# Will this change to a Trainium2 kernel pass its check?

The kernel runs 3 model parts in a row (unet, mamba780, pythia1b) on the 8 cores of one Trainium2 chip. It is written with Tile and Bass and kept as a source tree under src/, which a build step joins into one file. The check builds it, runs it in the instruction-level simulator with the race detector on, and compares the outputs with a reference. The source before the change passes.

## The change

~~~diff
--- a/src/common/consts.py
+++ b/src/common/consts.py
@@ -12,10 +12,10 @@
     ("nsel", "const", 3168, (96, 6), BF),
     ("pswap", "const", 3200, (128, 128), F32),
     ("dtap", "const", 5184, (128, 5, 4, 128), BF),
-    ("ga", "act", 33408, (128, 128), F32),
-    ("gb", "act", 33920, (128, 128), F32),
-    ("rsel", "act", 34432, (10, 3), BF),
-    ("gind", "act", 37504, (4, 128), F32),
+    ("rsel", "const", 1184, (10, 3), BF),
+    ("ga", "late", 10752, (128, 128), F32),
+    ("gb", "late", 11264, (128, 128), F32),
+    ("gind", "late", 11776, (4, 128), F32),
 ]
 NEG = -(2.0**100)
 def diagonal(nc, t, width, fill, shift=0):
@@ -65,5 +65,8 @@
     by_half = s.headsel[:].rearrange("h a (b e) -> h a b e", b=2)
     g.affine_select(out=by_half, in_=by_half, compare_op=OP.not_equal, fill=1.0, base=0, pattern=[[-2, 3], [-1, 2], [0, 64]], channel_multiplier=1)
     g.memset(s.dtrow[:], 0.0)
+    for t in (s.k0, s.k1, s.ks):
+        g.memset(t[64:65, :], 1.0)
+    g.memset(s.vaug[:, :, :, 64:65], 1.0)
     g.memset(s.vrow_p[:], 0.0)
 
--- a/src/common/exchange.py
+++ b/src/common/exchange.py
@@ -1,23 +1,25 @@
 from contextlib import contextmanager
 from src.common.types import GROUP
+LOCAL = 2
 @contextmanager
 def opened(k, outs, pieces):
-    with k.tc.collective(replica_groups=GROUP, shared_outs=outs, sems=pieces + 1) as cc:
+    with k.tc.collective(replica_groups=GROUP, shared_outs=outs, sems=pieces + LOCAL) as cc:
         yield cc
-def gather(k, cc, moves):
-    incs = [cc.remote_dma_broadcast_einops(out, in_, remote_sem=cc.sems[n], repeat=pattern, sizes=sizes, local_sem=cc.sems[-1])
-            for n, (out, in_, pattern, sizes) in enumerate(moves)]
-    finish(k, cc, moves, incs)
-def scatter(k, cc, moves):
-    incs = [cc.remote_dma_broadcast_einops(out, in_, remote_sem=cc.sems[n], rearrange=pattern, sizes=sizes, local_sem=cc.sems[-1])
-            for n, (out, in_, pattern, sizes) in enumerate(moves)]
-    finish(k, cc, moves, incs)
-def finish(k, cc, moves, incs):
+def exchange(k, cc, moves, form):
+    left, incs = k.nc.gpsimd.remote_dma_broadcast_local_sem_inc, []
+    for n, (out, in_, pattern, sizes) in enumerate(moves):
+        mine = cc.sems[n % LOCAL - LOCAL]
+        if n >= LOCAL:
+            cc.wait_inc(mine, left, acquire_for_writing=[moves[n - LOCAL][1]], block_collective=True)
+        incs.append(cc.remote_dma_broadcast_einops(out, in_, remote_sem=cc.sems[n], sizes=sizes, local_sem=mine, **{form: pattern}))
+    for n in range(max(0, len(moves) - LOCAL), len(moves)):
+        cc.wait_inc(cc.sems[n % LOCAL - LOCAL], left, acquire_for_writing=[moves[n][1]], block_collective=True)
     for n, inc in enumerate(incs):
         cc.wait_inc(cc.sems[n], inc, acquire=[moves[n][0]])
-    sources = list({id(m[1].tensor): m[1] for m in moves}.values())
-    cc.wait_inc(cc.sems[-1], k.nc.gpsimd.remote_dma_broadcast_local_sem_inc * len(moves), acquire_for_writing=[m[1] for m in moves] if len(sources) < len(moves) else sources,
-                block_collective=True)
+def gather(k, cc, moves):
+    exchange(k, cc, moves, "repeat")
+def scatter(k, cc, moves):
+    exchange(k, cc, moves, "rearrange")
 def channels(pieces, a, b, cols):
     rows = [a[32 * r : 32 * r + 32, 0:cols] for r in range(4)] + [b[:, 0:cols]]
     return [(pieces[r][:, :, 0:cols], rows[r], "R (p c) f -> S (R p) c f", dict(c=2, p=16)) for r in range(5)]
--- a/src/unet/attention.py
+++ b/src/unet/attention.py
@@ -3,20 +3,17 @@
 from src.common.vectors import head
 from src.unet.config import V_OWN
 from src.unet.intake import pieces
-MAX, NORM, COPY = {"s": 0, 0: 2, 1: 8}, {"s": 6, 0: 12, 1: 15}, {0: 14, 1: 17}
-ROW, EXP = {"s": 1, 0: 7, 1: 13}, {"s": (4, 5, 6, 7), 0: (9, 10, 12, 13), 1: (15, 16, 17, 18)}
-S1, TURN, S2 = {"s": (1, 2), 0: (5, 6, 10, 13), 1: (16, 17, 23, 24)}, {"s": 4, 0: 14, 1: 26}, {"s": (8, 9, 11, 12), 0: (18, 19, 21, 22), 1: (27, 28, 30, 31)}
-PV, XP = {"s": 15, 0: 25, 1: 32}, {"s": 20, 0: 29, 1: 33}
-PV_BANK, XP_BANK = {"s": 4, 0: 5, 1: 4}, {"s": 7, 0: 6, 1: 7}
 NT = {"s": 2, 0: 4, 1: 4}
 SLOT = {"s": 2, 0: 0, 1: 1}
+S1, TURN = {"s": (1, 2), 0: (4, 5, 10, 12), 1: (13, 15, 21, 23)}, {"s": 3, 0: 14, 1: 26}
+S2, PV, BACK = {"s": (6, 7, 8, 11), 0: (17, 18, 19, 22), 1: (27, 28, 29, 31)}, {"s": 20, 0: 25, 1: 32}, {"s": 24, 0: 30, 1: 33}
+BANK2 = {"s": (2, 3, 7, 2), 0: (3, 7, 2, 3), 1: (7, 2, 3, 7)}
+BANKP = {"s": 4, 0: 5, 1: 4}
+ROW, EXP = {"s": 1, 0: 7, 1: 14}, {"s": (2, 3, 4, 6), 0: (9, 10, 11, 12), 1: (15, 16, 17, 18)}
+MAX, NORM, COPY = {"s": (1, 2), 0: (3, 4, 5, 6), 1: (7, 8, 11, 12)}, {"s": 10, 0: 14, 1: 17}, {0: 15, 1: 18}
 class Heads:
     def __init__(self, s):
-        own = [slice(0, 64), slice(64, 128)]
-        self.q = {"s": s.qs[:], 0: s.qo[own[0]], 1: s.qo[own[1]]}
-        self.k = {"s": s.ks[:], 0: s.ko[own[0]], 1: s.ko[own[1]]}
-        self.row = {"s": s.negrow[0:1, 0, :], 0: s.negrow[0:1, 1, :], 1: s.negrow[64:65, 0, :]}
-        self.one = {"s": s.ones[0:1, :], 0: s.ones[0:1, :], 1: s.ones[64:65, :]}
+        self.q, self.k = {"s": s.qs, 0: s.q0, 1: s.q1}, {"s": s.ks, 0: s.k0, 1: s.k1}
         self.pt = {"s": s.pt0, 0: s.pt1, 1: s.pt0}
         self.tok = {"s": s.mixtoks, 0: s.mixtok0, 1: s.mixtok1}
         self.mix = {"s": s.mixs, 0: s.mix0, 1: s.mix1}
@@ -25,82 +22,76 @@
     x = pieces(k, "a")
     def first(h, tt, free):
         t.wait_ge(k.dve, free)
-        t.matmul(k.bank(tt % 2), lhsT=hd.q[h][:, 128 * tt : 128 * tt + 128], rhs=hd.k[h], start=True, stop=True).then_inc(k.pe, 1)
-    def values(pair):
-        for tt in (2 * pair, 2 * pair + 1):
-            for c in range(10):
-                m = t.matmul(k.bank(4 + pair, 128, 192, 192 * (tt % 2)), lhsT=x[c % 5][:, c // 5, 128 * tt : 128 * tt + 128], rhs=s.wqkv[:, c, V_OWN : V_OWN + 192],
-                             start=c == 0, stop=c == 9)
-        m.then_inc(k.pe, 1)
+        t.matmul(k.bank(tt % 2), lhsT=hd.q[h][0:64, 128 * tt : 128 * tt + 128], rhs=hd.k[h][0:64], start=True, stop=True).then_inc(k.pe, 1)
+    def values(tt):
+        for c in range(10):
+            m = t.matmul(k.bank(4 + tt // 2, 128, 192, 192 * (tt % 2)), lhsT=x[c % 5][:, c // 5, 128 * tt : 128 * tt + 128], rhs=s.wqkv[:, c, V_OWN : V_OWN + 192],
+                         start=c == 0, stop=c == 9)
+        if tt % 2:
+            m.then_inc(k.pe, 1)
     def turn(h):
-        t.wait_ge(k.dve, MAX[h] + NT[h])
+        t.wait_ge(k.dve, MAX[h][-1])
         for tt in range(NT[h]):
             m = t.matmul(k.bank(6, 1, 128, 128 * tt), lhsT=s.negm[:, 4 * SLOT[h] + tt : 4 * SLOT[h] + tt + 1], rhs=s.ident[:], start=True, stop=True)
         m.then_inc(k.pe, 1)
     def second(h, rt, free):
-        n = 128 * NT[h]
         t.wait_ge(k.act, free)
-        t.matmul(k.bank(2 + rt % 2, 128, n), lhsT=hd.k[h][:, 128 * rt : 128 * rt + 128], rhs=hd.q[h][:, 0:n], start=True, stop=False)
-        t.matmul(k.bank(2 + rt % 2, 128, n), lhsT=hd.one[h], rhs=hd.row[h][:, 0:n], start=False, stop=True).then_inc(k.pe, 1)
+        t.matmul(k.bank(BANK2[h][rt], 128, 128 * NT[h]), lhsT=hd.k[h][:, 128 * rt : 128 * rt + 128], rhs=hd.q[h][:], start=True, stop=True).then_inc(k.pe, 1)
     def mix(h):
         t.wait_ge(k.act, EXP[h][3])
         for tt in range(NT[h]):
             for rt in range(4):
-                m = t.matmul(k.bank(PV_BANK[h], 128, 65, 66 * tt), lhsT=hd.pt[h][:, rt, 128 * tt : 128 * tt + 128], rhs=s.vaug[:, rt, SLOT[h], 0:65], start=rt == 0, stop=rt == 3)
+                m = t.matmul(k.bank(BANKP[h], 128, 65, 66 * tt), lhsT=hd.pt[h][:, rt, 128 * tt : 128 * tt + 128], rhs=s.vaug[:, rt, SLOT[h], 0:65], start=rt == 0, stop=rt == 3)
         m.then_inc(k.pe, 1)
     def back(h):
-        t.wait_ge(k.dve, NORM[h] + 2)
+        t.wait_ge(k.dve, NORM[h])
         for tt in range(NT[h]):
-            m = t.matmul(k.bank(XP_BANK[h], 64, 128, 128 * tt), lhsT=hd.tok[h][:, tt, :], rhs=s.ident[:], start=True, stop=True)
+            m = t.matmul(k.bank(BANKP[h], 64, 128, 128 * tt), lhsT=hd.tok[h][:, tt, :], rhs=s.ident[:], start=True, stop=True)
         m.then_inc(k.pe, 1)
-    first("s", 0, 0), first("s", 1, 0), values(0), turn("s")
-    first(0, 0, 1), first(0, 1, 2), values(1)
-    second("s", 0, ROW["s"] + 1), second("s", 1, ROW["s"] + 1), first(0, 2, 3), second("s", 2, 4), second("s", 3, 5), first(0, 3, 4)
-    turn(0), mix("s"), first(1, 0, 5), first(1, 1, 6)
-    second(0, 0, ROW[0] + 1), second(0, 1, ROW[0] + 1), back("s"), second(0, 2, 9), second(0, 3, 10), first(1, 2, 9), first(1, 3, 10)
-    mix(0), turn(1)
-    second(1, 0, ROW[1] + 1), second(1, 1, ROW[1] + 1), back(0), second(1, 2, 15), second(1, 3, 16)
-    mix(1), back(1)
+    first("s", 0, 0), first("s", 1, 0), values(0), turn("s"), first(0, 0, 1), first(0, 1, 2)
+    second("s", 0, 1), second("s", 1, 1), second("s", 2, 1), values(1), first(0, 2, 3), second("s", 3, 2), first(0, 3, 4)
+    values(2), first(1, 0, 5), turn(0), first(1, 1, 6), values(3)
+    second(0, 0, 7), second(0, 1, 7), second(0, 2, 7), mix("s"), first(1, 2, 7), second(0, 3, 9), first(1, 3, 8), back("s")
+    mix(0), turn(1), second(1, 0, 14), second(1, 1, 14), second(1, 2, 14), back(0), second(1, 3, 15), mix(1), back(1)
 def scalar_engine(k, hd):
     s, a = k.s, k.nc.scalar
-    def values(pair, pe):
+    def values(half, pe):
         a.wait_ge(k.pe, pe)
-        a.copy(s.vaug[:, 2 * pair : 2 * pair + 2, :, 0:64], k.bank(4 + pair, 128, 384).rearrange("p (t h e) -> p t h e", t=2, h=3)).then_inc(k.act, 1)
+        a.copy(s.vaug[:, 2 * half : 2 * half + 2, :, 0:64], k.bank(4 + half, 128, 384).rearrange("p (t h e) -> p t h e", t=2, h=3)).then_inc(k.act, 1)
     def row(h):
         a.wait_ge(k.pe, TURN[h])
-        a.copy(hd.row[h][:, 0 : 128 * NT[h]], k.bank(6, 1, 128 * NT[h])).then_inc(k.act, 1)
-    def exps(h, rts):
+        a.copy(hd.q[h][64:65, :], k.bank(6, 1, 128 * NT[h])).then_inc(k.act, 1)
+    def exps(h, *rts):
         for rt in rts:
             a.wait_ge(k.pe, S2[h][rt])
-            a.activation(hd.pt[h][:, rt, 0 : 128 * NT[h]], k.bank(2 + rt % 2, 128, 128 * NT[h]), FN.Exp, scale=0.125).then_inc(k.act, 1)
-    values(0, 3), row("s"), values(1, 7), exps("s", range(4)), row(0), exps(0, (0, 1))
-    a.wait_ge(k.pe, XP["s"])
-    a.activation(s.mixs[:], k.bank(7, 64, 256), FN.Identity, bias=head(s, "bv_sh")[0:64]).then_inc(k.act, 1)
-    exps(0, (2, 3)), row(1), exps(1, range(4))
+            a.activation(hd.pt[h][:, rt, 0 : 128 * NT[h]], k.bank(BANK2[h][rt], 128, 128 * NT[h]), FN.Exp, scale=0.125).then_inc(k.act, 1)
+    row("s"), exps("s", 0, 1, 2), values(0, 9), exps("s", 3), row(0), values(1, 16), exps(0, 0, 1, 2, 3)
+    a.wait_ge(k.pe, BACK["s"])
+    a.activation(s.mixs[:], k.bank(4, 64, 256), FN.Identity, bias=head(s, "bv_sh")[0:64]).then_inc(k.act, 1)
+    row(1), exps(1, 0, 1, 2, 3)
 def vector_engine(k, hd):
     s, v = k.s, k.nc.vector
-    def maxima(h):
-        for tt in range(NT[h]):
+    def maxima(h, *tts):
+        for tt in tts:
             v.wait_ge(k.pe, S1[h][tt])
             v.reduce_max(s.negm[:, 4 * SLOT[h] + tt : 4 * SLOT[h] + tt + 1], k.bank(tt % 2), axis=X, negate=True).then_inc(k.dve, 1)
     def norm(h):
         n = NT[h]
-        o, rec = k.bank(PV_BANK[h], 128, 66 * n).rearrange("p (t e) -> p t e", e=66), s.rec[:, 4 * SLOT[h] : 4 * SLOT[h] + n]
+        o, rec = k.bank(BANKP[h], 128, 66 * n).rearrange("p (t e) -> p t e", e=66), s.rec[:, 4 * SLOT[h] : 4 * SLOT[h] + n]
         v.wait_ge(k.pe, PV[h])
         v.reciprocal(rec, o[:, :, 64]).then_inc(k.dve, 1)
-        v.wait_ge(k.dve, NORM[h] + 1)
+        v.wait_ge(k.dve, NORM[h] - 1)
         v.tensor_tensor(hd.tok[h][:], o[:, :, 0:64], rec.unsqueeze(2).broadcast_to([128, n, 64]), OP.mult).then_inc(k.dve, 1)
     def copy(h):
-        v.wait_ge(k.pe, XP[h])
-        v.tensor_scalar(hd.mix[h][:], k.bank(XP_BANK[h], 64), head(s, "bv_own")[64 * h : 64 * h + 64], None, OP.add).then_inc(k.dve, 1)
-    maxima("s"), maxima(0), norm("s"), maxima(1), norm(0), copy(0), norm(1), copy(1)
+        v.wait_ge(k.pe, BACK[h])
+        v.tensor_scalar(hd.mix[h][:], k.bank(BANKP[h], 64), head(s, "bv_own")[64 * h : 64 * h + 64], None, OP.add).then_inc(k.dve, 1)
+    maxima("s", 0, 1), maxima(0, 0, 1, 2, 3), maxima(1, 0, 1), norm("s"), maxima(1, 2, 3), norm(0), copy(0), norm(1), copy(1)
 def attend(k, loads):
     s = k.s
     hd = Heads(s)
-    k.nc.gpsimd.memset(s.vaug[:, :, :, 64:65], 1.0)
     with exchange.opened(k, [s.mixs_all[:], s.mix0_all[:], s.mix1_all[:]], 3) as cc:
-        every = [s.qs[:], s.qo[:], s.ks[:], s.ko[:], s.negm[:], s.negrow[:], s.vaug[:], s.pt0[:], s.pt1[:], s.mixtoks[:], s.mixtok0[:], s.mixtok1[:], s.ones[:], s.ident[:], s.rec[:], s.vu[:]]
-        done = {(k.pe, 7): [*(p[:] for p in pieces(k, "a")), s.wqkv[:]], (k.pe, 33): every, (k.act, 11): [s.mixs[:]], (k.act, 18): every,
+        every = [*(x[:] for x in (*hd.q.values(), *hd.k.values(), *hd.tok.values(), s.pt0, s.pt1, s.negm, s.vaug, s.ident, s.rec, s.vu))]
+        done = {(k.pe, 16): [*(p[:] for p in pieces(k, "a")), s.wqkv[:]], (k.pe, 33): every, (k.act, 13): [s.mixs[:]], (k.act, 18): every,
                 (k.dve, 15): [s.mix0[:]], (k.dve, 18): [s.mix1[:], *every, *k.whole(0, 2, 4, 5, 6, 7)]}
         with k.tc.tile_critical(name="unet_attention", done=done):
             stream.issue(k, done, loads, [(k.pe, 3)])
--- a/src/unet/plan.py
+++ b/src/unet/plan.py
@@ -22,13 +22,14 @@
     ("qtmp", "act", 30976, (64, 256), F32),
     ("nrm", "act", 32000, (128, 32), F32),
     ("xt", "act", 32128, (128, 4, 160), BF),
-    ("qo", "act", 33408, (128, 512), BF),
-    ("ko", "act", 34432, (128, 512), BF),
-    ("ks", "act", 35456, (64, 512), BF),
-    ("qs", "act", 36480, (64, 256), BF),
-    ("negm", "act", 36992, (128, 12), BF),
-    ("rec", "act", 37024, (128, 12), F32),
-    ("negrow", "act", 37120, (128, 2, 512), BF),
+    ("q0", "act", 33408, (65, 512), BF),
+    ("q1", "act", 34432, (65, 512), BF),
+    ("qs", "act", 35456, (65, 256), BF),
+    ("k0", "act", 35968, (65, 512), BF),
+    ("k1", "act", 36992, (65, 512), BF),
+    ("ks", "act", 38016, (65, 512), BF),
+    ("negm", "act", 39040, (128, 12), BF),
+    ("rec", "act", 39072, (128, 12), F32),
     ("vaug", "act", 39168, (128, 4, 3, 66), BF),
     ("y0a", "act", 33408, (128, 512), BF),
     ("y0b", "act", 34432, (32, 512), BF),
--- a/src/unet/qkv.py
+++ b/src/unet/qkv.py
@@ -7,8 +7,8 @@
     nc, s = k.nc, k.s
     v, a = nc.vector, nc.scalar
     h = pieces(k, "a")
-    done = {(k.pe, 3): [*(p[:] for p in h), s.wqkv[:], *k.whole(0, 2)], (k.act, 2): [s.ks[:], s.ko[:], s.vu[:], *k.whole(0)],
-            (k.dve, 3): [s.qs[:], s.qo[:], s.qtmp[:], s.hsel[:], s.vu[:], *k.whole(0, 2)]}
+    done = {(k.pe, 3): [*(p[:] for p in h), s.wqkv[:], *k.whole(0, 2)], (k.act, 3): [s.ks[:], s.k0[:], s.k1[:], s.vu[:], *k.whole(0)],
+            (k.dve, 4): [s.qs[:], s.q0[:], s.q1[:], s.qtmp[:], s.hsel[:], s.vu[:], *k.whole(0, 2)]}
     with k.tc.tile_critical(name="unet_qkv", done=done):
         stream.issue(k, done, loads, [(k.pe, 1)])
         for r, piece in enumerate(h):
@@ -18,13 +18,17 @@
                 if r == 4:
                     m.then_inc(k.pe, 1)
         a.wait_ge(k.pe, 1)
-        a.activation(s.ks[:], k.bank(0)[64:128], FN.Identity, bias=head(s, "bk_sh")[0:64]).then_inc(k.act, 1)
+        a.activation(s.ks[0:64], k.bank(0)[64:128], FN.Identity, bias=head(s, "bk_sh")[0:64]).then_inc(k.act, 1)
         a.wait_ge(k.pe, 2)
-        a.activation(s.ko[:], k.bank(1), FN.Identity, bias=head(s, "bk_own")).then_inc(k.act, 1)
+        for n, dst in enumerate((s.k0, s.k1)):
+            rows = slice(64 * n, 64 * n + 64)
+            a.activation(dst[0:64], k.bank(1)[rows], FN.Identity, bias=head(s, "bk_own")[rows]).then_inc(k.act, 1)
         v.wait_ge(k.pe, 1)
         v.tensor_scalar(s.qtmp[:], k.bank(0, 64, 256, 256), s.hsel[0:64, 1:2], head(s, "bq_sh")[0:64], OP.mult, OP.add).then_inc(k.dve, 1)
         v.wait_ge(k.dve, 1)
-        v.scalar_tensor_tensor(s.qs[:], k.bank(0, 64, 256), s.hsel[0:64, 0:1], s.qtmp[:], OP.mult, OP.add).then_inc(k.dve, 1)
+        v.scalar_tensor_tensor(s.qs[0:64], k.bank(0, 64, 256), s.hsel[0:64, 0:1], s.qtmp[:], OP.mult, OP.add).then_inc(k.dve, 1)
         v.wait_ge(k.pe, 3)
-        v.tensor_scalar(s.qo[:], k.bank(2), head(s, "bq_own"), None, OP.add).then_inc(k.dve, 1)
+        for n, dst in enumerate((s.q0, s.q1)):
+            rows = slice(64 * n, 64 * n + 64)
+            v.tensor_scalar(dst[0:64], k.bank(2)[rows], head(s, "bq_own")[rows], None, OP.add).then_inc(k.dve, 1)
 
~~~

## Review

The change moves tiles in two layout tables, rewrites the exchange waits and reorders the attention engines. Which files does src/ hold, so that the users of these tables can be located?

~~~text
$ wc -l src/*
    1 src/NAME
  206 src/build.py
   33 src/common/arena.py
   68 src/common/consts.py
   23 src/common/exchange.py
   41 src/common/groupnorm.py
   26 src/common/kit.py
   15 src/common/stream.py
    8 src/common/types.py
   77 src/common/vectors.py
   45 src/loads.py
   27 src/main.py
   11 src/mamba/config.py
   41 src/mamba/intake.py
   55 src/mamba/output.py
   52 src/mamba/plan.py
   92 src/mamba/project.py
   60 src/mamba/ssd.py
   27 src/mamba/steps.py
   64 src/mamba/tail.py
   19 src/pythia/cache.py
    8 src/pythia/config.py
   94 src/pythia/heads.py
   51 src/pythia/intake.py
   35 src/pythia/output.py
   42 src/pythia/plan.py
   59 src/schedule.py
  110 src/unet/attention.py
    5 src/unet/config.py
   71 src/unet/conv.py
   38 src/unet/intake.py
   44 src/unet/plan.py
   48 src/unet/proj.py
   29 src/unet/qkv.py
 1625 total
~~~

The list shows src/common/arena.py with 33 lines, not yet opened. How does it turn a region name and an offset into an address, and does it check overlaps?

~~~text
$ cat -n src/common/arena.py | sed -n '1,33p'
1	from types import SimpleNamespace
2	from src.common.types import BF, F32, P
3	TOTAL = 212480
4	ZONES = {
5	    "w_unet": (0, 34560),
6	    "w_mamba": (34560, 36256),
7	    "w_pythia": (70816, 77824),
8	    "late": (148640, 12288),
9	    "const": (160928, 10752),
10	    "act": (171680, 40800),
11	}
12	SIZE = {BF: 2, F32: 4}
13	def width(shape, dtype):
14	    n = SIZE[dtype]
15	    for d in shape[1:]:
16	        n *= d
17	    return n
18	def place(nc, plans):
19	    nc.alloc_sbuf_tensor("slab_head", [P, 8], F32)
20	    base = nc.sbuf_base + (-nc.sbuf_base) % 128
21	    nc.alloc_sbuf_tensor("slab", [P, (TOTAL + 128) // 4], F32)
22	    s = SimpleNamespace()
23	    for name, zone, offset, shape, dtype in (row for plan in plans for row in plan):
24	        start, size = ZONES[zone]
25	        assert offset % 32 == 0 and offset + width(shape, dtype) <= size, (name, offset, width(shape, dtype), size)
26	        setattr(s, name, nc.alloc_sbuf_tensor_at(name, list(shape), dtype, offset=base + start + offset))
27	    return s
28	def banks(nc):
29	    out = []
30	    for b in (0, 2):
31	        pair = nc.alloc_psum_tensor(f"bank{b}", [P, 1024], F32)
32	        out += [(pair, 0), (pair, 512)]
33	    return out + [(nc.alloc_psum_tensor(f"bank{b}", [P, 512], F32), 0) for b in range(4, 8)]
~~~

src/common/arena.py lines 4 to 26 show fixed zones with a bounds assertion at line 25 and no overlap check; ga, gb and gind at late 10752 to 12288 end exactly at the zone size 12288. Which other tensors lie in the late and const zones?

~~~text
$ grep -rnE '"(late|const)", ' src
src/mamba/plan.py:9:    *[(f"xf{n}", "late", 2560 + 1536 * n, (128, 2, 384), BF) for n in range(5)],
src/mamba/plan.py:10:    *[(f"mgall{n}", "late", 6144 * (n % 2), (128, 8, 384), BF) for n in range(3)],
src/mamba/plan.py:32:    ("xres24", "late", 10240, (24, 192), BF),
src/mamba/plan.py:33:    ("ones96", "late", 10624, (96, 384), F32),
src/pythia/plan.py:12:    ("yg", "const", 5184, (24, 2048), BF),
src/pythia/plan.py:13:    ("lst", "const", 9280, (24, 4, 6), F32),
src/pythia/plan.py:14:    ("lmv", "const", 9376, (24, 4), F32),
src/common/consts.py:3:    ("ident", "const", 0, (128, 128), BF),
src/common/consts.py:4:    ("identf", "const", 256, (128, 128), F32),
src/common/consts.py:5:    ("ones", "const", 768, (128, 128), BF),
src/common/consts.py:6:    ("onesf", "const", 1024, (128, 8), F32),
src/common/consts.py:7:    ("qsel", "const", 1056, (128, 32), BF),
src/common/consts.py:8:    ("epsc", "const", 1120, (128, 2), F32),
src/common/consts.py:9:    ("mhalf", "const", 1152, (128, 1), F32),
src/common/consts.py:10:    ("negmask", "const", 1376, (128, 128), BF),
src/common/consts.py:11:    ("sel", "const", 1632, (96, 6, 128), BF),
src/common/consts.py:12:    ("nsel", "const", 3168, (96, 6), BF),
src/common/consts.py:13:    ("pswap", "const", 3200, (128, 128), F32),
src/common/consts.py:14:    ("dtap", "const", 5184, (128, 5, 4, 128), BF),
src/common/vectors.py:3:    ("vrow_u", "const", 3712, (10, 160), BF),
src/common/vectors.py:4:    ("uvec", "const", 4032, (128, 10, 2), F32),
src/common/vectors.py:5:    ("vu", "const", 4384, (128, 6), F32),
src/common/vectors.py:6:    ("hsel", "const", 4416, (128, 2), F32),
src/common/vectors.py:7:    ("gam", "const", 4448, (128, 12), BF),
src/common/vectors.py:8:    ("gamf", "const", 4480, (128, 12), F32),
src/common/vectors.py:9:    ("skipv", "const", 4544, (128, 3), F32),
src/common/vectors.py:10:    ("dtc", "const", 4576, (96, 5), F32),
src/common/vectors.py:11:    ("vm", "const", 4608, (128, 23), F32),
src/common/vectors.py:12:    ("vp", "const", 4704, (128, 80), F32),
src/unet/plan.py:7:    ("wo1", "late", 0, (64, 8, 160), BF),
src/unet/plan.py:36:    ("pt0", "late", 2560, (128, 4, 512), BF),
src/unet/plan.py:37:    ("pt1", "late", 6656, (128, 4, 512), BF),
~~~

The attention file is the largest part of the change, and only the diff of it has been seen. What do the current lines wait on?

~~~text
$ cat -n src/unet/attention.py | sed -n '1,80p'
1	from src.common import exchange, stream
2	from src.common.types import FN, OP, X
3	from src.common.vectors import head
4	from src.unet.config import V_OWN
5	from src.unet.intake import pieces
6	MAX, NORM, COPY = {"s": 0, 0: 2, 1: 8}, {"s": 6, 0: 12, 1: 15}, {0: 14, 1: 17}
7	ROW, EXP = {"s": 1, 0: 7, 1: 13}, {"s": (4, 5, 6, 7), 0: (9, 10, 12, 13), 1: (15, 16, 17, 18)}
8	S1, TURN, S2 = {"s": (1, 2), 0: (5, 6, 10, 13), 1: (16, 17, 23, 24)}, {"s": 4, 0: 14, 1: 26}, {"s": (8, 9, 11, 12), 0: (18, 19, 21, 22), 1: (27, 28, 30, 31)}
9	PV, XP = {"s": 15, 0: 25, 1: 32}, {"s": 20, 0: 29, 1: 33}
10	PV_BANK, XP_BANK = {"s": 4, 0: 5, 1: 4}, {"s": 7, 0: 6, 1: 7}
11	NT = {"s": 2, 0: 4, 1: 4}
12	SLOT = {"s": 2, 0: 0, 1: 1}
13	class Heads:
14	    def __init__(self, s):
15	        own = [slice(0, 64), slice(64, 128)]
16	        self.q = {"s": s.qs[:], 0: s.qo[own[0]], 1: s.qo[own[1]]}
17	        self.k = {"s": s.ks[:], 0: s.ko[own[0]], 1: s.ko[own[1]]}
18	        self.row = {"s": s.negrow[0:1, 0, :], 0: s.negrow[0:1, 1, :], 1: s.negrow[64:65, 0, :]}
19	        self.one = {"s": s.ones[0:1, :], 0: s.ones[0:1, :], 1: s.ones[64:65, :]}
20	        self.pt = {"s": s.pt0, 0: s.pt1, 1: s.pt0}
21	        self.tok = {"s": s.mixtoks, 0: s.mixtok0, 1: s.mixtok1}
22	        self.mix = {"s": s.mixs, 0: s.mix0, 1: s.mix1}
23	def tensor_engine(k, hd):
24	    s, t = k.s, k.nc.tensor
25	    x = pieces(k, "a")
26	    def first(h, tt, free):
27	        t.wait_ge(k.dve, free)
28	        t.matmul(k.bank(tt % 2), lhsT=hd.q[h][:, 128 * tt : 128 * tt + 128], rhs=hd.k[h], start=True, stop=True).then_inc(k.pe, 1)
29	    def values(pair):
30	        for tt in (2 * pair, 2 * pair + 1):
31	            for c in range(10):
32	                m = t.matmul(k.bank(4 + pair, 128, 192, 192 * (tt % 2)), lhsT=x[c % 5][:, c // 5, 128 * tt : 128 * tt + 128], rhs=s.wqkv[:, c, V_OWN : V_OWN + 192],
33	                             start=c == 0, stop=c == 9)
34	        m.then_inc(k.pe, 1)
35	    def turn(h):
36	        t.wait_ge(k.dve, MAX[h] + NT[h])
37	        for tt in range(NT[h]):
38	            m = t.matmul(k.bank(6, 1, 128, 128 * tt), lhsT=s.negm[:, 4 * SLOT[h] + tt : 4 * SLOT[h] + tt + 1], rhs=s.ident[:], start=True, stop=True)
39	        m.then_inc(k.pe, 1)
40	    def second(h, rt, free):
41	        n = 128 * NT[h]
42	        t.wait_ge(k.act, free)
43	        t.matmul(k.bank(2 + rt % 2, 128, n), lhsT=hd.k[h][:, 128 * rt : 128 * rt + 128], rhs=hd.q[h][:, 0:n], start=True, stop=False)
44	        t.matmul(k.bank(2 + rt % 2, 128, n), lhsT=hd.one[h], rhs=hd.row[h][:, 0:n], start=False, stop=True).then_inc(k.pe, 1)
45	    def mix(h):
46	        t.wait_ge(k.act, EXP[h][3])
47	        for tt in range(NT[h]):
48	            for rt in range(4):
49	                m = t.matmul(k.bank(PV_BANK[h], 128, 65, 66 * tt), lhsT=hd.pt[h][:, rt, 128 * tt : 128 * tt + 128], rhs=s.vaug[:, rt, SLOT[h], 0:65], start=rt == 0, stop=rt == 3)
50	        m.then_inc(k.pe, 1)
51	    def back(h):
52	        t.wait_ge(k.dve, NORM[h] + 2)
53	        for tt in range(NT[h]):
54	            m = t.matmul(k.bank(XP_BANK[h], 64, 128, 128 * tt), lhsT=hd.tok[h][:, tt, :], rhs=s.ident[:], start=True, stop=True)
55	        m.then_inc(k.pe, 1)
56	    first("s", 0, 0), first("s", 1, 0), values(0), turn("s")
57	    first(0, 0, 1), first(0, 1, 2), values(1)
58	    second("s", 0, ROW["s"] + 1), second("s", 1, ROW["s"] + 1), first(0, 2, 3), second("s", 2, 4), second("s", 3, 5), first(0, 3, 4)
59	    turn(0), mix("s"), first(1, 0, 5), first(1, 1, 6)
60	    second(0, 0, ROW[0] + 1), second(0, 1, ROW[0] + 1), back("s"), second(0, 2, 9), second(0, 3, 10), first(1, 2, 9), first(1, 3, 10)
61	    mix(0), turn(1)
62	    second(1, 0, ROW[1] + 1), second(1, 1, ROW[1] + 1), back(0), second(1, 2, 15), second(1, 3, 16)
63	    mix(1), back(1)
64	def scalar_engine(k, hd):
65	    s, a = k.s, k.nc.scalar
66	    def values(pair, pe):
67	        a.wait_ge(k.pe, pe)
68	        a.copy(s.vaug[:, 2 * pair : 2 * pair + 2, :, 0:64], k.bank(4 + pair, 128, 384).rearrange("p (t h e) -> p t h e", t=2, h=3)).then_inc(k.act, 1)
69	    def row(h):
70	        a.wait_ge(k.pe, TURN[h])
71	        a.copy(hd.row[h][:, 0 : 128 * NT[h]], k.bank(6, 1, 128 * NT[h])).then_inc(k.act, 1)
72	    def exps(h, rts):
73	        for rt in rts:
74	            a.wait_ge(k.pe, S2[h][rt])
75	            a.activation(hd.pt[h][:, rt, 0 : 128 * NT[h]], k.bank(2 + rt % 2, 128, 128 * NT[h]), FN.Exp, scale=0.125).then_inc(k.act, 1)
76	    values(0, 3), row("s"), values(1, 7), exps("s", range(4)), row(0), exps(0, (0, 1))
77	    a.wait_ge(k.pe, XP["s"])
78	    a.activation(s.mixs[:], k.bank(7, 64, 256), FN.Identity, bias=head(s, "bv_sh")[0:64]).then_inc(k.act, 1)
79	    exps(0, (2, 3)), row(1), exps(1, range(4))
80	def vector_engine(k, hd):
~~~

Hazards to close: ga, gb, gind versus xres24, ones96 and mgall1, PSUM banks in attention, pe/act/dve counts, collective semaphores and local waits. The read of src/unet/attention.py stopped before the vector engine and attend, at line 80. What do lines 80 to 110 hold, and which banks and collectives follow?

~~~text
$ cat -n src/unet/attention.py | sed -n '80,110p'
80	def vector_engine(k, hd):
81	    s, v = k.s, k.nc.vector
82	    def maxima(h):
83	        for tt in range(NT[h]):
84	            v.wait_ge(k.pe, S1[h][tt])
85	            v.reduce_max(s.negm[:, 4 * SLOT[h] + tt : 4 * SLOT[h] + tt + 1], k.bank(tt % 2), axis=X, negate=True).then_inc(k.dve, 1)
86	    def norm(h):
87	        n = NT[h]
88	        o, rec = k.bank(PV_BANK[h], 128, 66 * n).rearrange("p (t e) -> p t e", e=66), s.rec[:, 4 * SLOT[h] : 4 * SLOT[h] + n]
89	        v.wait_ge(k.pe, PV[h])
90	        v.reciprocal(rec, o[:, :, 64]).then_inc(k.dve, 1)
91	        v.wait_ge(k.dve, NORM[h] + 1)
92	        v.tensor_tensor(hd.tok[h][:], o[:, :, 0:64], rec.unsqueeze(2).broadcast_to([128, n, 64]), OP.mult).then_inc(k.dve, 1)
93	    def copy(h):
94	        v.wait_ge(k.pe, XP[h])
95	        v.tensor_scalar(hd.mix[h][:], k.bank(XP_BANK[h], 64), head(s, "bv_own")[64 * h : 64 * h + 64], None, OP.add).then_inc(k.dve, 1)
96	    maxima("s"), maxima(0), norm("s"), maxima(1), norm(0), copy(0), norm(1), copy(1)
97	def attend(k, loads):
98	    s = k.s
99	    hd = Heads(s)
100	    k.nc.gpsimd.memset(s.vaug[:, :, :, 64:65], 1.0)
101	    with exchange.opened(k, [s.mixs_all[:], s.mix0_all[:], s.mix1_all[:]], 3) as cc:
102	        every = [s.qs[:], s.qo[:], s.ks[:], s.ko[:], s.negm[:], s.negrow[:], s.vaug[:], s.pt0[:], s.pt1[:], s.mixtoks[:], s.mixtok0[:], s.mixtok1[:], s.ones[:], s.ident[:], s.rec[:], s.vu[:]]
103	        done = {(k.pe, 7): [*(p[:] for p in pieces(k, "a")), s.wqkv[:]], (k.pe, 33): every, (k.act, 11): [s.mixs[:]], (k.act, 18): every,
104	                (k.dve, 15): [s.mix0[:]], (k.dve, 18): [s.mix1[:], *every, *k.whole(0, 2, 4, 5, 6, 7)]}
105	        with k.tc.tile_critical(name="unet_attention", done=done):
106	            stream.issue(k, done, loads, [(k.pe, 3)])
107	            tensor_engine(k, hd)
108	            scalar_engine(k, hd)
109	            vector_engine(k, hd)
110	        exchange.gather(k, cc, [(dst[:], src[:], "R p f -> S p R f", None) for dst, src in ((s.mixs_all, s.mixs), (s.mix0_all, s.mix0), (s.mix1_all, s.mix1))])
~~~

The collectives rely on Tile's collective object, whose sems and wait_inc are in lib/. Where are collective, wait_inc and block_collective defined?

~~~text
$ grep -rnE 'def (collective|wait_inc|remote_dma_broadcast_einops|tile_critical)|block_collective|remote_dma_broadcast_local_sem_inc' lib/concourse
(library or docs, not printed)
~~~

lib/concourse/tile.py lines 600 to 806 define the waits and line 2027 the fit test. In the change, PE mix("s") waits act 6 after act 7, but reads vaug rows 2 and 3 that act 8 writes, a likely data race. Which callers in src/ open collectives, with how many pieces?

~~~text
$ grep -rnE 'exchange\.|cc\.|collective|def prepare|def local_moves|tc = |TileContext|sems' src
src/mamba/intake.py:6:def local_moves(k):
src/mamba/output.py:7:    with exchange.opened(k, [s.mg24all[:], s.ss24all[:]], 2) as cc:
src/mamba/output.py:8:        exchange.gather(k, cc, [(s.mg24all[:], s.mg24[:].rearrange("p n t -> p (n t)"), "R p f -> S p R f", None), (s.ss24all[:], s.ss24[:], "R p f -> S (R p) f", None)])
src/mamba/output.py:24:    with exchange.opened(k, [dst[:]], 1) as cc:
src/mamba/output.py:25:        exchange.gather(k, cc, [(dst[:], k.s.mloc[:, a, :], "R p f -> S p R f", None)])
src/mamba/output.py:41:    with exchange.opened(k, [s.ssall[:]], 1) as cc:
src/mamba/output.py:42:        exchange.gather(k, cc, [(s.ssall[:], s.ssrow[:], "R p f -> S p R f", None)])
src/mamba/output.py:43:    with exchange.opened(k, [rows], 1) as cc:
src/mamba/output.py:54:        exchange.gather(k, cc, [(rows, s.y1[:], "R p a c -> S p a (R c)", None)])
src/mamba/steps.py:3:def prepare(k):
src/pythia/intake.py:9:    with exchange.opened(k, [dst], 1) as cc:
src/pythia/intake.py:10:        exchange.gather(k, cc, [(dst, s.y1t[:], "R p f -> S p R f", None)])
src/pythia/output.py:7:    with exchange.opened(k, [s.parts8[:]], 1) as cc:
src/pythia/output.py:19:        exchange.scatter(k, cc, [(s.parts8[:], s.part[:], "R p (S f) -> S p R f", None)])
src/pythia/output.py:24:    with exchange.opened(k, [dst], 1) as cc:
src/pythia/output.py:34:        exchange.gather(k, cc, [(dst, s.res[:], "R p f -> S p R f", None)])
src/common/exchange.py:5:    with k.tc.collective(replica_groups=GROUP, shared_outs=outs, sems=pieces + 1) as cc:
src/common/exchange.py:8:    incs = [cc.remote_dma_broadcast_einops(out, in_, remote_sem=cc.sems[n], repeat=pattern, sizes=sizes, local_sem=cc.sems[-1])
src/common/exchange.py:12:    incs = [cc.remote_dma_broadcast_einops(out, in_, remote_sem=cc.sems[n], rearrange=pattern, sizes=sizes, local_sem=cc.sems[-1])
src/common/exchange.py:17:        cc.wait_inc(cc.sems[n], inc, acquire=[moves[n][0]])
src/common/exchange.py:19:    cc.wait_inc(cc.sems[-1], k.nc.gpsimd.remote_dma_broadcast_local_sem_inc * len(moves), acquire_for_writing=[m[1] for m in moves] if len(sources) < len(moves) else sources,
src/common/exchange.py:20:                block_collective=True)
src/unet/proj.py:12:    with exchange.opened(k, [*(p[:] for p in xf), rows], 6) as cc:
src/unet/proj.py:48:        exchange.gather(k, cc, [*exchange.channels(xf, s.y0a, s.y0b, 384), (rows, s.y0tok[:], "R p a c -> S p a (R c)", None)])
src/unet/intake.py:18:    with exchange.opened(k, [p[:] for p in out], 5) as cc:
src/unet/intake.py:38:        exchange.gather(k, cc, exchange.channels(out, s.hla, s.hlb, T))
src/unet/conv.py:41:    with exchange.opened(k, [p[:] for p in out], 5) as cc:
src/unet/conv.py:67:        exchange.gather(k, cc, exchange.channels(out, s.hla, s.hlb, T))
src/unet/attention.py:101:    with exchange.opened(k, [s.mixs_all[:], s.mix0_all[:], s.mix1_all[:]], 3) as cc:
src/unet/attention.py:110:        exchange.gather(k, cc, [(dst[:], src[:], "R p f -> S p R f", None) for dst, src in ((s.mixs_all, s.mixs), (s.mix0_all, s.mix0), (s.mix1_all, s.mix1))])
~~~

The grep pointed to lib/concourse/tile.py line 2027 for collective_fits and line 2110 for collective_slots_wanted. How many semaphore slots does a collective take?

~~~text
$ cat -n lib/concourse/tile.py | sed -n '2027,2106p'
(library or docs, not printed)
~~~

The fit test at lib/concourse/tile.py line 2042 compares sems with NUM_COLLECTIVE_SEM_LANES; src/unet/proj.py line 12 passes six pieces, so eight semaphores after the change. What is NUM_COLLECTIVE_SEM_LANES?

~~~text
$ grep -rnE NUM_COLLECTIVE_SEM_LANES lib/concourse
(library or docs, not printed)
~~~

The order rule for SBUF decides whether the vaug read of mix("s") is reported. Which lines of lib/concourse hold the race detector?

~~~text
$ grep -rnE 'class .*(Race|Conflict)|[Hh]appens.before|race detector (reports|flags|checks)|unordered access' lib/concourse
(library or docs, not printed)
~~~

The lib grep pointed to lib/concourse/race_detector.pyi lines 41 to 112, and gave no value for NUM_COLLECTIVE_SEM_LANES. Does the RaceDetector class work by ordering?

~~~text
$ cat -n lib/concourse/race_detector.pyi | sed -n '1,80p'
(library or docs, not printed)
~~~

The grep on the constant pointed to lib/concourse/tile.py line 1495, inside a description of semaphore slots. Does the text about it state the default size of the ring from which src/unet/proj.py's eight semaphores come?

~~~text
$ cat -n lib/concourse/tile.py | sed -n '1470,1530p'
(library or docs, not printed)
~~~

The text at lib/concourse/tile.py lines 1492 to 1495 gives a default ring of eight collective semaphores, as many as src/unet/proj.py's six pieces plus LOCAL 2 ask for. The stub of the race detector names engine clocks, so likely an ordering check. One question for the run is whether the read of vaug rows 2 and 3 by mix("s") is reported.

## Verdict

1. Layout: ga, gb and gind end at the late zone's 12288, past pt1's end 10752; ones96 and mgall1 overlap them, and Tile's ordering there is likely, unread. rsel ends at const 1190, before negmask 1376. q0 to vaug do not overlap in act.
2. Exchange: each local semaphore is waited before its next send; eight semaphores for src/unet/proj.py fit the default ring of eight.
3. qkv: ACT makes three increments and DVE four, as its done table says.
4. Attention banks: bank 4 is reused by mix("s") after act 5, bank 5 by mix(0) after act 12, banks 2, 3 and 7 after the exps that read them. The counts reach pe 33, act 18, dve 18 without a cycle.
5. Vaug: before, ACT ran values(1) as act 3, ahead of exps("s"), so mix("s"), waiting for EXP["s"][3] = 7, followed both copies. Now ACT runs row("s") 1, exps 2 to 4, values(0) 5, exp 6, row(0) 7, values(1) 8. PE mix("s") waits for 6, and second(0, ...) ahead of it for 7. It reads vaug for rt 0 to 3, while act 8 writes rows 2 and 3. No PE wait ahead of it reaches act 8, and that ACT copy waits just for pe 16.
6. This weighs most: an unordered write and read of vaug, so a data race.

Forecast: data race.

## The check

~~~text
tile_stack_unet_mamba780_pythia1b.py: 32 modules, 1453 lines
E   concourse.bass_interp.WorkerRaceCondition: Worker process crashed during simulation: 1 (exit code 1), 2 (exit code 1), 3 (exit code 1), 4 (exit code 1), 5 (exit code 1), 6 (exit code 1), 7 (exit code 1), 8 (exit code 1)
E   Worker 1 raised bass_rust.RaceCondition: Single-core race (core 0)
E   READ(timed_kernel/vaug_165) without proper synchronization with prior op WRITE(timed_kernel/vaug_165) which is Activation instruction #37, but this READ is only synchronized with Activation instructions through #36.
E   Prior Instruction I-1339 : ACT TensorCopy wait:S[pe]>=50 out=[dt.bfloat16@timed_kernel/vaug_165_set+396:[[792, 128], [66, 6], [1, 64]]] in=[dt.float32@bank5_set:[[512, 128], [1, 384]]]  update:S[act]++1 layer=timed_kernel
E   Current Instruction I-1252 :  PE Matmult out=[dt.float32@bank4_set:[[512, 128], [1, 65]]] in=[dt.bfloat16@timed_kernel/vaug_165_set+528:[[792, 128], [1, 65]], dt.bfloat16@timed_kernel/pt0_169_set+1024:[[2048, 128], [1, 128]]] start_tensor_calc=False stop_tensor_calc=False tile_size=(128, 128) tile_position=(0, 0)  layer=timed_kernel
E   Prior WRITE AP: PhysicalAccessPattern(ap=[[792, 128], [66, 6], [1, 64]], offset=396, dtype=dt.bfloat16, dynamic_ap_info=None, memref='timed_kernel/vaug_165', memsetref='timed_kernel/vaug_165_set', shape_register=None, bass_ap=None)
E   Current READ AP: PhysicalAccessPattern(ap=[[792, 128], [1, 65]], offset=528, dtype=dt.bfloat16, dynamic_ap_info=None, memref='timed_kernel/vaug_165', memsetref='timed_kernel/vaug_165_set', shape_register=None, bass_ap=None)
E   Shadow view of prior WRITE:953
E   Shadow view of current READ:961
E   Prior Instruction Traceback:
E     File "test_sim_stack_unet_mamba780_pythia1b.py", line 1161, in test_tile_stack_unet_mamba780_pythia1b
E       _rtest()
E     File "test_sim_stack_unet_mamba780_pythia1b.py", line 867, in test_tile_stack_unet_mamba780_pythia1b
E       _ret = tile_stack_unet_mamba780_pythia1b_kernel(tc, ins, outs)
E     File "src/main.py:27, in tile_stack_unet_mamba780_pythia1b_kernel
E       schedule__run(k)
E     File "src/schedule.py:8, in schedule__run
E       schedule__unet(k)
E     File "src/schedule.py:30, in schedule__unet
E       unet_attention__attend(k, loads__scores(k))
E     File "src/unet/attention.py:99, in unet_attention__attend
E       unet_attention__scalar_engine(k, hd)
E     File "src/unet/attention.py:68, in unet_attention__scalar_engine
E       row("s"), exps("s", 0, 1, 2), values(0, 9), exps("s", 3), row(0), values(1, 16), exps(0, 0, 1, 2, 3)
E     File "src/unet/attention.py:60, in values
E       a.copy(s.vaug[:, 2 * half : 2 * half + 2, :, 0:64], k.bank(4 + half, 128, 384).rearrange("p (t h e) -> p t h e", t=2, h=3)).then_inc(k.act, 1)
E   Current Instruction Traceback:
E     File "test_sim_stack_unet_mamba780_pythia1b.py", line 1161, in test_tile_stack_unet_mamba780_pythia1b
E       _rtest()
E     File "test_sim_stack_unet_mamba780_pythia1b.py", line 867, in test_tile_stack_unet_mamba780_pythia1b
E       _ret = tile_stack_unet_mamba780_pythia1b_kernel(tc, ins, outs)
E     File "src/main.py:27, in tile_stack_unet_mamba780_pythia1b_kernel
E       schedule__run(k)
E     File "src/schedule.py:8, in schedule__run
E       schedule__unet(k)
E     File "src/schedule.py:30, in schedule__unet
E       unet_attention__attend(k, loads__scores(k))
E     File "src/unet/attention.py:98, in unet_attention__attend
E       unet_attention__tensor_engine(k, hd)
E     File "src/unet/attention.py:54, in unet_attention__tensor_engine
...
E     File "src/unet/attention.py:44, in mix
E       m = t.matmul(k.bank(unet_attention__BANKP[h], 128, 65, 66 * tt), lhsT=hd.pt[h][:, rt, 128 * tt : 128 * tt + 128], rhs=s.vaug[:, rt, unet_attention__SLOT[h], 0:65], start=rt == 0, stop=rt == 3)
E   caused by RuntimeError: in instruction I-1252: OpDebugInfo(OpDebugInfoData { op_name: None, tensorizer_id: None, filename: Some("tile_stack_unet_mamba780_pythia1b.py"), lineno: Some(977), bass_funcname: Some("unet_attention__tensor_engine.<locals>.mix"), kernel_name: Some("test_tile_stack_unet_mamba780_pythia1b:timed_kernel"), 
E   (The other workers' errors are in this exception's `raised`, and on stderr.)
1 failed
~~~

## Finding the cause

The run did report the read of vaug by mix("s"): Activation instruction 37 writes it and the PE read is synchronized through 36. The message agrees with the counts act 8 and act 7 in src/unet/attention.py. Does a wait of mix for act 8 cure the race, with no further fault behind it?

The message names a PE matmul in mix that reads vaug at element offset 528 (rt 2, slot 2), unordered with the ACT copy values(1, 16), which writes vaug from offset 396, rt 2 and 3. The changed scalar_engine line runs row("s") 1, exps 2 to 4, values(0) 5, exp 6, row(0) 7 and values(1) 8. The mix("s") call waits for EXP["s"][3] = 6, and second(0, ...) ahead of it waits for 7, so no PE wait up to and including that of mix("s") reaches act 8. Before the change values(1) was act 3, ahead of all exps, and EXP["s"][3] = 7 covered both copies. Moving values(1, 16) behind exps("s") and row(0), without raising the wait in mix, set it off. The copy itself needs pe 16, which precedes mix("s") at pe 20, so waiting for it makes no cycle.

~~~diff
--- a/src/unet/attention.py
+++ b/src/unet/attention.py
@@ -5,6 +5,7 @@
 from src.unet.intake import pieces
 NT = {"s": 2, 0: 4, 1: 4}
 SLOT = {"s": 2, 0: 0, 1: 1}
+VALUES = 8
 S1, TURN = {"s": (1, 2), 0: (4, 5, 10, 12), 1: (13, 15, 21, 23)}, {"s": 3, 0: 14, 1: 26}
 S2, PV, BACK = {"s": (6, 7, 8, 11), 0: (17, 18, 19, 22), 1: (27, 28, 29, 31)}, {"s": 20, 0: 25, 1: 32}, {"s": 24, 0: 30, 1: 33}
 BANK2 = {"s": (2, 3, 7, 2), 0: (3, 7, 2, 3), 1: (7, 2, 3, 7)}
@@ -38,7 +39,7 @@
         t.wait_ge(k.act, free)
         t.matmul(k.bank(BANK2[h][rt], 128, 128 * NT[h]), lhsT=hd.k[h][:, 128 * rt : 128 * rt + 128], rhs=hd.q[h][:], start=True, stop=True).then_inc(k.pe, 1)
     def mix(h):
-        t.wait_ge(k.act, EXP[h][3])
+        t.wait_ge(k.act, max(VALUES, EXP[h][3]))
         for tt in range(NT[h]):
             for rt in range(4):
                 m = t.matmul(k.bank(BANKP[h], 128, 65, 66 * tt), lhsT=hd.pt[h][:, rt, 128 * tt : 128 * tt + 128], rhs=s.vaug[:, rt, SLOT[h], 0:65], start=rt == 0, stop=rt == 3)
~~~

The check likely passes: mix("s") now waits for act 8, after both vaug copies, while mix(0) and mix(1) keep their waits for 12 and 18. No cycle arises, since act 8 needs pe 16 at most. Values and outputs likely match the reference.

~~~text
tile_stack_unet_mamba780_pythia1b.py: 32 modules, 1454 lines
Relative error of output 0 in the simulator: 3.061e-03
Relative error of output 1 in the simulator: 4.607e-03
Relative error of output 2 in the simulator: 5.397e-03
1 passed
~~~

The fix was run again with one part left out at a time (lines of the changed kernel):
- src/unet/attention.py:8: needed; without it: E   NameError: name 'VALUES' is not defined
- src/unet/attention.py:41: needed; without it: E   concourse.bass_interp.WorkerRaceCondition: Worker process crashed during simulation: 1 (exit code 1), 2 (exit code 1), 3 (exit code 1), 4 (exit code 1), 5 (exit code 1), 6 (exit code 1), 7 (exit c

## Why

In src/unet/attention.py the change moves the second ACT copy into vaug, now values(1, 16), which writes rt 2 and 3, behind exps("s", 3) and row(0), so it becomes act 8. On PE, mix("s") reads vaug for rt 0 to 3 but waits for act 6, and second(0, ...) ahead of it for 7. The run raised RaceCondition: the read of vaug was synchronized through Activation instruction 36, while instruction 37 wrote it. With the wait in mix raised to at least 8 the check passed; with that part left out WorkerRaceCondition came back.

In the source before the change and the version that passed, mix("s") awaited an act count, 7 and 8, that reached the second vaug copy, act 3 and 8; in the version that failed, the highest act count PE had awaited by then, 7, stopped short of act 8.

Read before the verdict: src/common/arena.py:1-33, src/unet/attention.py:1-80, src/unet/attention.py:80-110, lib/concourse/tile.py:2027-2106, lib/concourse/race_detector.pyi:1-80, lib/concourse/tile.py:1470-1530.
